# Will this change to a Trainium2 kernel pass its check?

The kernel runs 3 model parts in a row (t5enc, olmod, granited) on the 8 cores of one Trainium2 chip. It is written with Tile and Bass and kept as a source tree under src/, which a build step joins into one file. The check builds it, runs it in the instruction-level simulator with the race detector on, and compares the outputs with a reference. The source before the change passes.

## The change

~~~diff
--- a/src/schedule.py
+++ b/src/schedule.py
@@ -22,9 +22,9 @@
     F01 X2 F02 F03 X3 F04 O4 O5 X4 X5
 """
 FEED_FORWARD = """
-    sent load_down olmod.allocate olmod.load_qkv olmod.load_keys:12 olmod.rows
-    L1 G:0,2 C:2,3 G:2,4 C:4,5 G:4,5 olmod.load_values:1 L2 L3 G:5,7 J0 D0 part:0,0 sent L4 L5 G:7,9 first_rows sent
-    part:0,1 J1 olmod.masks G:9,11 olmod.keys:0 J2 G:11,13 olmod.load_values:5 olmod.keys:1 J3 I0 olmod.x
+    sent olmod.allocate olmod.load_qkv olmod.load_keys:12 olmod.rows
+    L1 G:0,2 C:2,3 G:2,4 C:4,5 G:4,5 olmod.load_values:1 J0 D0 part:0,0 sent L2 L3 G:5,7 L4 L5 G:7,8 first_rows sent
+    part:0,1 J1 olmod.masks G:8,11 olmod.keys:0 J2 G:11,13 olmod.load_values:5 olmod.keys:1 J3 I0 olmod.x
     olmod.turn_x olmod.keys:2 olmod.rotation olmod.queries olmod.keys:3 olmod.squares sent olmod.gain olmod.keys:4
     J4 olmod.keys:5 olmod.new_values olmod.load_values:10 olmod.no_tokens olmod.place_values J5 olmod.keys:6
     olmod.rotate olmod.tables olmod.keys:7,8 olmod.norm_qk olmod.keys:9 olmod.place_qk olmod.keys:10,11
--- a/src/t5enc/loads.py
+++ b/src/t5enc/loads.py
@@ -27,13 +27,10 @@
         L.w_o, ins["w_o"][:, :].rearrange("(r p j) n -> p r j n", p=P, j=2),
         L.w_o[:].rearrange("p (r j) n -> p r j n", j=2),
     )
-    s.run("t5_ffn", [
-        w_o,
-        *(hidden(L, n, m, name) for n in range(len(SLICES)) for m, name in enumerate(("w_gate", "w_up"))),
-    ])
-def down(L):
-    w = by_tile(L.ins["w_down"])
-    L.stream.run("t5_down", [Load(L.w_d, w[:, j, :], L.w_d[:, j, :], hold=1, lanes=5, piece=2048) for j in range(NF)])
+    w_d = by_tile(ins["w_down"])
+    down = [Load(L.w_d, w_d[:, j, :], L.w_d[:, j, :], piece=1024) for j in range(NF)]
+    first, second, last = ([hidden(L, n, m, name) for m, name in enumerate(("w_gate", "w_up"))] for n in range(3))
+    s.run("t5_ffn", [w_o, *first, *second, *down, *last])
 def hidden(L, n, m, name):
     lo, hi = SLICES[n]
     return Load(L.w_gu[n], by_tile(L.ins[name])[:, :, span(lo, hi - lo)], L.w_gu[n][:, m])
--- a/src/t5enc/steps.py
+++ b/src/t5enc/steps.py
@@ -98,7 +98,6 @@
     return {
         "F": lambda ij: up(*divmod(ij, 10)),
         "C": columns,
-        "load_down": lambda: loads.down(L),
         "sent": lambda: L.stream.payload_sent(),
         "L": lambda i: stats.ffn_row(L, i),
         "G": lambda n, m: ffn.ffn_unit(L, ORDER[n:m]),
~~~

## Review

The diff moves the w_down loads from their own stream run into t5_ffn, drops hold and lanes, and reorders FEED_FORWARD. How are the loads declared in src/t5enc/loads.py, from the hunk, what does SLICES feed, and what did the hold and lanes of w_down stand beside?

~~~text
$ cat -n src/t5enc/loads.py | sed -n '1,60p'
1	from concourse import bass
2	from src.common.base import P
3	from src.common.layout import by_block, by_tile, span
4	from src.common.stream import Load
5	from src.t5enc.config import DC, HALF, HEADS, NB, NF, NT, SLICES, STRIP
6	def x_tile(L, i):
7	    return Load(L.x[i], L.ins["x"][i * P : (i + 1) * P, :])
8	def w_halves(L, name, which):
9	    src = by_block(L.ins[name][:, :], HALF)
10	    w = L.w_qkv[which]
11	    return [Load(w, src[h], w[:, span(h, 1, HALF), :]) for h in range(2)]
12	def first(L):
13	    s, (low, high) = L.stream, w_halves(L, "w_k", 1)
14	    gains = L.ins["g_a"][:].rearrange("(h p j) -> p h j", p=P, j=HALF)
15	    s.vectors("t5_gain", [(L.g_a, L.g_a[:].rearrange("p (h j) -> p h j", j=HALF), gains)])
16	    s.run("t5_x01", [x_tile(L, 0), x_tile(L, 1)])
17	    s.plain(low)
18	    s.run("t5_x2", [x_tile(L, 2)])
19	    s.plain(high)
20	def rest(L):
21	    s, ins = L.stream, L.ins
22	    s.run("t5_x35", [*(x_tile(L, i) for i in range(3, NT)), *w_halves(L, "w_q", 0), *w_halves(L, "w_v", 2)])
23	    strips = [Load(L.bias[h], bass.AP(ins["pos_bias"], h * NB, [[1, P], [1, STRIP]])) for h in range(HEADS)]
24	    with L.nc.allow_non_contiguous_dma(reason="256 gains, 2 per partition"):
25	        s.run("t5_bias", [*strips, Load(L.g_m, ins["g_m"][:].rearrange("(m p) -> p m", p=P))])
26	    w_o = Load(
27	        L.w_o, ins["w_o"][:, :].rearrange("(r p j) n -> p r j n", p=P, j=2),
28	        L.w_o[:].rearrange("p (r j) n -> p r j n", j=2),
29	    )
30	    s.run("t5_ffn", [
31	        w_o,
32	        *(hidden(L, n, m, name) for n in range(len(SLICES)) for m, name in enumerate(("w_gate", "w_up"))),
33	    ])
34	def down(L):
35	    w = by_tile(L.ins["w_down"])
36	    L.stream.run("t5_down", [Load(L.w_d, w[:, j, :], L.w_d[:, j, :], hold=1, lanes=5, piece=2048) for j in range(NF)])
37	def hidden(L, n, m, name):
38	    lo, hi = SLICES[n]
39	    return Load(L.w_gu[n], by_tile(L.ins[name])[:, :, span(lo, hi - lo)], L.w_gu[n][:, m])
40	def residual(L):
41	    x = L.ins["x"][:, :].rearrange("(i p) n -> p i n", p=P)
42	    L.stream.own(L.xs[:], x[:, :, bass.ds(L.kit.rank * DC, DC)])
~~~

The lines showed rest() builds t5_ffn from w_o plus hidden() for each of SLICES, and down() runs t5_down with hold=1, lanes=5, piece=2048. Load comes from src/common/stream.py by the import on line 4, and the stream likely does too. What do hold, lanes and piece do there, and what does run wait for and increment?

~~~text
$ cat -n src/common/stream.py | sed -n '1,80p'
1	from contextlib import nullcontext
2	from typing import Any, NamedTuple
3	class Load(NamedTuple):
4	    tile: Any
5	    src: Any
6	    part: Any = None
7	    piece: int | None = None
8	    hold: int = 0
9	    lanes: int = 0
10	class Stream:
11	    LANES = 10
12	    def __init__(self, tc):
13	        self.tc, self.nc = tc, tc.nc
14	        self.ring = [tc.alloc_semaphore(f"lane{n}") for n in range(self.LANES)]
15	        self.lanes, self.lane = self.LANES, -1
16	        self.payloads = tc.alloc_semaphore("payloads")
17	        self.log = []
18	    def run(self, name, loads):
19	        count, done, moves = [0] * self.LANES, {}, []
20	        for load in loads:
21	            self.lanes = load.lanes or self.lanes
22	            lane = self.lane = (self.lane + 1) % self.lanes
23	            moves.append((load, self.ring[lane], count[lane]))
24	            count[lane] += 16
25	            done.setdefault((self.ring[lane], count[lane]), []).append(load.tile)
26	        with self.tc.tile_critical(name=name, done=done) as section:
27	            for load, sem, before in moves:
28	                self._start(load, sem, before)
29	        self.log.append(section.name)
30	    def _start(self, load, sem, before):
31	        sp = self.nc.sync
32	        if load.hold:
33	            sp.wait_ge(self.payloads, load.hold)
34	        if before:
35	            sp.wait_ge(sem, before)
36	        out = load.tile[:] if load.part is None else load.part
37	        kw = {} if load.piece is None else {"max_dma_last_dim": load.piece}
38	        sp.dma_start(out=out, in_=load.src, **kw).then_inc(sem, 16)
39	    def plain(self, *loads):
40	        for load in loads:
41	            kw = {} if load.piece is None else {"max_dma_last_dim": load.piece}
42	            self.log.append(self.nc.sync.dma_start(out=load.part, in_=load.src, **kw).ins.name)
43	    def payload_sent(self):
44	        self.nc.gpsimd.nop().then_inc(self.payloads, 1)
45	    def vectors(self, name, moves, scattered=None):
46	        nc, sem = self.nc, self.tc.alloc_semaphore(name)
47	        tiles = list({id(t): t for t, _, _ in moves}.values())
48	        short = nc.allow_non_contiguous_dma(reason=scattered) if scattered else nullcontext()
49	        with short, self.tc.tile_critical(name=name, done={(sem, 16 * len(moves)): tiles}) as section:
50	            for _, part, src in moves:
51	                nc.scalar.dma_start(out=part, in_=src).then_inc(sem, 16)
52	        self.log.append(section.name)
53	    def own(self, out, src):
54	        self.log.append(self.nc.gpsimd.dma_start(out=out, in_=src).ins.name)
~~~

Line 21 keeps self.lanes from one load to the next run, so lanes=5 outlives t5_down; lines 32-35 make SP wait on payloads and on a lane count local to the run. The w_gu loads use SLICES and the w_d loads use NF, both from src/t5enc/config.py, imported on line 5. What sizes and slices are they?

~~~text
$ cat -n src/t5enc/config.py | sed -n '1,60p'
1	from src.common.base import EVERY, N_CORES, P
2	T, D, FF = 768, 2048, 5120
3	NT = T // P
4	HEADS, DH = 4, 64
5	DC = D // N_CORES
6	FC = FF // N_CORES
7	KT_D = D // P
8	HALF = KT_D // 2
9	NF = FC // P
10	RMS_EPS = 1e-6
11	NB = 2 * T - 1
12	STRIP = T + (NT - 1) * P
13	N_SN, N_PB, N_PT = 2, 4, 8
14	N_XY = 3
15	N_HID = 5
16	NEXT = 48
17	DVE_ONLY = (1,)
18	SLICES = ((0, 2), (2, 4), (4, 5))
19	ORDER = [(1, j) for j in range(NF)] + [(i, j) for j in range(NF) for i in range(2, NT)]
20	SSQ_GROUPS = ((0,), (1,), (2, 3), (4, 5))
21	SPEC = {
22	    "w_q": (None, EVERY),
23	    "w_k": (None, EVERY),
24	    "w_v": (None, EVERY),
25	    "pos_bias": (EVERY, None),
26	    "w_o": (None, EVERY),
27	    "g_m": (EVERY,),
28	    "w_gate": (None, EVERY),
29	    "w_up": (None, EVERY),
30	    "w_down": (EVERY, None),
31	}
~~~

The ring and the lane that Stream keeps carry over to later runs, and w_d and w_gu need their place in memory. The names w_d, w_gu, hold, lanes and SLICES come from the hunk in loads.py. Where in src/ are w_d, w_gu, lanes, hold, SLICES, payload and load log used?

~~~text
$ grep -rnE 'w_d\b|w_gu|lanes=|hold=|SLICES|payload|stream\.log|\.run\(|ORDER\b|tile_critical' src
src/olmod/down.py:3:from src.common.exchange import SLICES
src/olmod/down.py:36:    L.ex.scatter("z", L.z_all[:], L.z_mine[:], SLICES)
src/olmod/down.py:37:    L.stream.payload_sent()
src/olmod/down.py:55:    L.stream.payload_sent()
src/olmod/attn.py:57:    L.stream.payload_sent()
src/olmod/loads.py:17:    L.stream.run("olmod_qkv", [
src/olmod/loads.py:18:        Load(t, src, piece=PIECE, lanes=LANES, hold=QKV_HOLDS.get(n, 0)) for n, (t, src) in enumerate(zip(L.wqkv, srcs))
src/olmod/loads.py:26:        loads.append(Load(t, flat[:, n, :], hold=holds.get(n, 0), **how))
src/olmod/loads.py:27:    L.stream.run(f"olmod_{name}{upto}", loads)
src/olmod/loads.py:29:    cached(L, L.kc, "k_past", L.at_keys, upto, KEY_HOLDS, dict(lanes=LANES, piece=PIECE))
src/olmod/loads.py:31:    cached(L, L.vc, "v_past", L.at_values, upto, {}, dict(lanes=LANES, piece=PIECE))
src/olmod/loads.py:34:    L.stream.run("olmod_wo", [Load(L.wo, by_partition(L.ins["w_o"]), piece=PIECE)])
src/olmod/loads.py:42:        loads.append(Load(t, src, piece=PIECE, hold=GATE_UP_HOLDS.get(n, 0), lanes=LANES))
src/olmod/loads.py:43:    L.stream.run(f"olmod_gate_up{upto}", loads)
src/olmod/loads.py:66:    L.stream.run("olmod_down", [
src/olmod/loads.py:67:        Load(t, src, piece=piece, hold=DOWN_HOLDS.get(k, 0)) for k, (t, src, piece) in islice(L.down_order, n)
src/olmod/residual.py:24:    L.stream.payload_sent()
src/schedule.py:74:        see_all(kit.tc, kit.nc.sync, kit.stream.log, ex.log)
src/common/section.py:7:        return self.tc.tile_critical(name=self.name, done=done)
src/common/stream.py:16:        self.payloads = tc.alloc_semaphore("payloads")
src/common/stream.py:26:        with self.tc.tile_critical(name=name, done=done) as section:
src/common/stream.py:33:            sp.wait_ge(self.payloads, load.hold)
src/common/stream.py:43:    def payload_sent(self):
src/common/stream.py:44:        self.nc.gpsimd.nop().then_inc(self.payloads, 1)
src/common/stream.py:49:        with short, self.tc.tile_critical(name=name, done={(sem, 16 * len(moves)): tiles}) as section:
src/common/exchange.py:9:SLICES = "R p (S f) -> S p R f"
src/common/exchange.py:34:    def arrive(self, key, aps, hold=False):
src/common/exchange.py:44:        return lambda: self.forget_own_send(key, self.arrive(key, [dst], hold=True))
src/granited/mlp.py:29:    L.stream.payload_sent()
src/granited/attn.py:65:    L.stream.payload_sent()
src/granited/loads.py:43:            when = dict(hold=HOLDS.get(n, 0), lanes=LANES.get(n, 0))
src/granited/loads.py:46:    L.stream.run(f"granited_{l}_{upto}", loads)
src/granited/residual.py:8:ORDER = [(which, l) for l in range(LAYERS) for which in (1, 0)]
src/granited/residual.py:17:    which, l = ORDER[n]
src/granited/residual.py:36:    L.stream.payload_sent()
src/granited/residual.py:47:    if L.sent < len(ORDER) - 1:
src/t5enc/down.py:3:from src.common.exchange import SLICES
src/t5enc/down.py:13:            hid, w = L.hid[i % N_HID][:, span(j, 1)], L.w_d[:, j, span(q, 1, WIDE)]
src/t5enc/down.py:20:    L.ex.scatter(("part", i, half), part_view(L, i)[rows], src, SLICES)
src/t5enc/down.py:40:    L.ex.arrive(("out", 0), [out_view(L)], hold=True)
(62 lines in all)
~~~

With NF=5, ORDER opens with row 1 over j=0..4, so of the G units 0 to 4 only unit 4 falls in SLICES entry 2, the last. Where w_d and w_gu lie was cut from the 62 lines. The grep named src/schedule.py line 74. What order do its lists give and how are steps run?

~~~text
$ cat -n src/schedule.py | sed -n '1,80p'
1	from src.common.handover import keep_rows
2	from src.common.order import see_all
3	from src.common.script import Runner
4	from src.granited import steps as granited
5	from src.granited.config import B as GRANITED_ROWS
6	from src.olmod import steps as olmod
7	from src.olmod.config import B as OLMOD_ROWS
8	from src.t5enc import plan
9	from src.t5enc import steps as t5enc
10	START = """
11	    B6 T0 U0 B1 T1 U1 B1 K0 T2 R0 K1 E0 R1 U2 E1 T3 K2 R2 E2 U3 T4 K3 R3 U4 E3 T5 K4 R4 K5 E4 U5
12	    R5 E5 Q0 V0
13	"""
14	ATTENTION = """
15	    S0 Q2 S1 Q1 P0 V5 S2 V1 P1 V4 S3 V3 P2 S4 V2 P3 S5 A0 Q3 A1 N0 P4 M0 A2 P5 S6 Q4 S7 A3 N1
16	    Q5 P6 M1 S8 A4 Y0 P7 A5 S9 N2 O0 P8 A6 X0 S10 H1 A7 M2 N3 P9 S11 O1
17	"""
18	LAST_ATTENTION = """
19	    A8 M3 A9 N4 P10 Y3 P11 X1 M4 A10 A11 F00 N5 O2 O3 M5
20	"""
21	FIRST_HIDDEN = """
22	    F01 X2 F02 F03 X3 F04 O4 O5 X4 X5
23	"""
24	FEED_FORWARD = """
25	    sent load_down olmod.allocate olmod.load_qkv olmod.load_keys:12 olmod.rows
26	    L1 G:0,2 C:2,3 G:2,4 C:4,5 G:4,5 olmod.load_values:1 L2 L3 G:5,7 J0 D0 part:0,0 sent L4 L5 G:7,9 first_rows sent
27	    part:0,1 J1 olmod.masks G:9,11 olmod.keys:0 J2 G:11,13 olmod.load_values:5 olmod.keys:1 J3 I0 olmod.x
28	    olmod.turn_x olmod.keys:2 olmod.rotation olmod.queries olmod.keys:3 olmod.squares sent olmod.gain olmod.keys:4
29	    J4 olmod.keys:5 olmod.new_values olmod.load_values:10 olmod.no_tokens olmod.place_values J5 olmod.keys:6
30	    olmod.rotate olmod.tables olmod.keys:7,8 olmod.norm_qk olmod.keys:9 olmod.place_qk olmod.keys:10,11
31	    olmod.scores olmod.load_values:12 olmod.late
32	"""
33	OLMOD = """
34	    load_output load_gate_up:4 softmax t5enc.D:1,0,2 weights values:0,10 t5enc.Z0 t5enc.D:1,2,4 values:10,12
35	    load_gate_up:16 mix t5enc.part:1 t5enc.G:13,17 granited.allocate output t5enc.G:17,21 load_down:6 norm_y t5enc.G:21,22
36	    residual t5enc.G:22,25 residual_rows t5enc.Z1 hidden granited.load_early down t5enc.D2
37	    granited.load_gate_up:0,3 granited.vectors granited.constants granited.keys:0,0,1,2 settle sum t5enc.part:2
38	    granited.own_gains granited.open_x
39	"""
40	GRANITED = """
41	    load_gate_up:0,7 load:0 t5enc.D3 t5enc.part:3 keys:0,3 olmod.norm first_x rope
42	    olmod.result:0 project:0 olmod.result:1 x attend:0 t5enc.Z2 t5enc.D4 load_x out:0 t5enc.Z3 t5enc.D5 mlp:0
43	    load_gate_up:1,7 tables idle:10 down:0 load:1 next:1 keys:1,0,1,2,3 idle:4 project:1 heard t5enc.part:4 t5enc.part:5
44	    attend:1 idle:16 out:1 t5enc.Z4 idle:16
45	    mlp:1 t5enc.Z5 load_gate_up:2,7 tables idle:10 down:1 load:2 next:2 t5enc.rows keys:2,0,1,2,3 idle:4 project:2
46	    attend:2 t5enc.W0 t5enc.W1 t5enc.W2 t5enc.W3 t5enc.W4 t5enc.W5 idle:9 out:2 idle:9 mlp:2 idle:9 down:2
47	"""
48	def program(kit, t5, ol, gr):
49	    ex, arena = kit.ex, kit.arena
50	    run = Runner({
51	        "t5enc": t5enc.steps(t5),
52	        "olmod": olmod.steps(ol) | {"x": lambda: keep_rows(kit.nc, plan.out_rows(t5, OLMOD_ROWS), ol.xn[:])},
53	        "granited": granited.steps(gr) | {"x": lambda: granited.take_x(gr, ol.res[0:GRANITED_ROWS, :])},
54	    })
55	    t5enc.open_layer(t5)
56	    ol.ss_all, gr.before = plan.next_landing(t5, 2 * OLMOD_ROWS), ol
57	    olmod.open_layer(ol)
58	    run("t5enc", START)
59	    t5enc.late_constants(t5)
60	    with ex.block(plan.block(t5)):
61	        plan.attention_banks(t5)
62	        run("t5enc", ATTENTION)
63	        t5.ring = arena.banks("t5enc last attention")
64	        run("t5enc", LAST_ATTENTION)
65	        t5.ring = arena.banks("t5enc first hidden")
66	        run("t5enc", FIRST_HIDDEN)
67	        t5.ring, t5.down_ring, t5.sums_ring = (arena.banks(f"t5enc {n}") for n in ("ffn", "down", "sums"))
68	        run("t5enc", FEED_FORWARD)
69	    t5.ring, t5.down_ring = arena.banks("t5enc late"), arena.banks("t5enc last")
70	    with ex.block(olmod.block(ol, plan.late_landings(t5), 2)):
71	        run("olmod", OLMOD)
72	    with ex.block(granited.block(gr, plan.late_landings(t5), 4)):
73	        run("granited", GRANITED)
74	        see_all(kit.tc, kit.nc.sync, kit.stream.log, ex.log)
75	        run("granited", "finish")
~~~

Line 36 of src/t5enc/loads.py and line 13 of src/t5enc/down.py use w_d, but its placement was not printed. The names w_d and w_gu come from the hunk. Where under src/t5enc are w_d, w_gu, w_o and hid placed and read?

~~~text
$ grep -rnE 'w_d\b|w_gu|w_o\b|\bhid\b|loads\.' src/t5enc
src/t5enc/down.py:13:            hid, w = L.hid[i % N_HID][:, span(j, 1)], L.w_d[:, j, span(q, 1, WIDE)]
src/t5enc/down.py:14:            L.nc.tensor.matmul(bank[:], hid, w, start=j == 0, stop=j == NF - 1)
src/t5enc/config.py:26:    "w_o": (None, EVERY),
src/t5enc/plan.py:34:    L.w_gu = [weights(f"w_gu{lo}", [2, KT_D, (hi - lo) * P]) for lo, hi in SLICES]
src/t5enc/plan.py:35:    L.w_d = down("w_d", [NF, D])
src/t5enc/plan.py:41:    L.w_o = z("w_o", [KT_D, DC])
src/t5enc/plan.py:60:    L.hid = [z(f"hid{n}", [NF * P]) for n in range(N_HID)]
src/t5enc/plan.py:90:    return L.w_gu[n][:, half, k, (j - SLICES[n][0]) * P : (j + 1 - SLICES[n][0]) * P]
src/t5enc/steps.py:13:    loads.first(L)
src/t5enc/steps.py:23:    loads.rest(L)
src/t5enc/steps.py:29:    loads.residual(L)
src/t5enc/steps.py:101:        "load_down": lambda: loads.down(L),
src/t5enc/ffn.py:23:    return times(L.nc, L.hid[i % N_HID][:, j * P : (j + 1) * P], g[:], gu[:, P : 2 * P])
src/t5enc/ffn.py:38:        pe=[*(L.w_gu[n] for n in sorted(slices)), *(L.xy[i] for i in sorted(tiles))],
src/t5enc/ffn.py:41:        mul=[*L.gu[:n], *L.gl[:n], *(L.hid[i % N_HID] for i in sorted(tiles))],
src/t5enc/loads.py:26:    w_o = Load(
src/t5enc/loads.py:27:        L.w_o, ins["w_o"][:, :].rearrange("(r p j) n -> p r j n", p=P, j=2),
src/t5enc/loads.py:28:        L.w_o[:].rearrange("p (r j) n -> p r j n", j=2),
src/t5enc/loads.py:31:        w_o,
src/t5enc/loads.py:36:    L.stream.run("t5_down", [Load(L.w_d, w[:, j, :], L.w_d[:, j, :], hold=1, lanes=5, piece=2048) for j in range(NF)])
src/t5enc/loads.py:39:    return Load(L.w_gu[n], by_tile(L.ins[name])[:, :, span(lo, hi - lo)], L.w_gu[n][:, m])
src/t5enc/wo.py:17:        pairs = [(L.w_o[:, k, cols], mix[:, k // 2, span(k % 2, 1)]) for k in range(KT_D)]
~~~

Lines 34-60 of src/t5enc/plan.py place w_gu, w_d, w_o and hid. N_HID is 5, so by line 23 of ffn.py rows 0 and 5 share hid[0]; ORDER index 8 is (5,0), and D0 stands ahead of it both before and after. What zones hold w_d and w_gu?

~~~text
$ cat -n src/t5enc/plan.py | sed -n '14,93p'
14	LAND = 24 * KIB
15	SN_O = 0
16	PB_O = SN_O + N_SN * T * 4
17	PT_O = PB_O + N_PB * T * 2
18	JUNK_O = PT_O
19	SCRATCH = PT_O + N_PT * T * 2
20	def allocate(L):
21	    a = L.arena
22	    L.all_rows = L.nc.dram_tensor("t5_rows", [T, D], BF16)[:, :]
23	    e, f = a.zone("e"), a.zone("f")
24	    L.land, L.scratch = e("land", [LAND // 2]), f("scratch", [SCRATCH // 2])
25	    L.at_k = e.next
26	    w_k, w_q, w_v = (e(name, [KT_D, DC]) for name in ("w_k", "w_q", "w_v"))
27	    L.w_qkv = [w_q, w_k, w_v]
28	    L.xt, L.xyraw = cut(L.land, 0, [KT_D, T]), cut(L.land, XYRAW_O, [2, T])
29	    L.junk = cut(L.scratch, JUNK_O, [D])
30	    x, xy = a.zone("b"), a.zone("b")
31	    L.x = [x(f"x{i}", [D]) for i in range(NT)]
32	    L.xy = [xy(f"xy{i}", [16 * P]) for i in range(NT)]
33	    weights, down = a.zone("d"), a.zone("c")
34	    L.w_gu = [weights(f"w_gu{lo}", [2, KT_D, (hi - lo) * P]) for lo, hi in SLICES]
35	    L.w_d = down("w_d", [NF, D])
36	    attention(L, a.zone("a"))
37	    strips, ffn = a.zone("g"), a.zone("g")
38	    L.bias = [strips(f"bias{h}", [STRIP]) for h in range(HEADS)]
39	    feed_forward(L, ffn, a.zone("h"))
40	def attention(L, z):
41	    L.w_o = z("w_o", [KT_D, DC])
42	    L.qt, L.kt = z("qt", [2, T]), z("kt", [2, T])
43	    L.rb = z("rb", [T], F32)
44	    L.xs, L.xres = z("xs", [NT, DC]), z("xres", [2, T])
45	    L.mixq = [z(f"mixq{n}", [DC]) for n in range(2)]
46	    L.mixt = [z(f"mixt{n}", [2 * P]) for n in range(2)]
47	    L.xyp = [z(f"xyp{n}", [2 * P]) for n in range(N_XY)]
48	    L.sq = [z(f"sq{n}", [2 * P]) for n in range(N_XY)]
49	    L.ssqcol = [z(f"ssqcol{n}", [32]) for n in range(2)]
50	    L.ssqrow = [z(f"ssqrow{n}", [32 * len(group)]) for n, group in enumerate(SSQ_GROUPS)]
51	    L.v = z("v", [NT, HEADS, DH + 1])
52	    L.flip = z("flip", [P])
53	    L.g_a, L.g_af, L.g_m = z("g_a", [KT_D]), z("g_af", [KT_D], F32), z("g_m", [2])
54	    L.ssx, L.rstd, L.split = z("ssx", [NT], F32), z("rstd", [NT], F32), z("split", [NT, 2])
55	    L.nmax = z("nmax", [2 * 2 * NT], F32)
56	    L.rinv = z("rinv", [NT, HEADS], F32)
57	    z.next = z.hi - 32
58	    L.mhalf = z("mhalf", [1], F32)
59	def feed_forward(L, z, sums):
60	    L.hid = [z(f"hid{n}", [NF * P]) for n in range(N_HID)]
61	    L.gu = [z(f"gu{n}", [2 * P]) for n in range(3)]
62	    L.gl = [z(f"gl{n}", [P]) for n in range(3)]
63	    L.rb2 = [z(f"rb2_{n}", [P], F32) for n in range(N_HID)]
64	    L.sst = cut(L.land, SST_O, [2, 8, 32])
65	    L.sum, L.mine0 = cut(L.land, SUM_O, [DC], F32), cut(L.land, SST_O, [DC])
66	    L.ssq = [sums(f"ssq_in{n}", [8 * 32 * len(group)]) for n, group in enumerate(SSQ_GROUPS)]
67	    L.ssq2, L.rstd2, L.split2 = sums("ssq2", [NT, 8], F32), sums("rstd2", [NT], F32), sums("split2", [NT, 2])
68	def attention_banks(L):
69	    a = L.arena
70	    L.pt_bank, (L.o_bank,), L.s = a.fixed("t5enc exps"), a.fixed("t5enc products"), a.fixed("t5enc scores", 1024)
71	    L.ring = a.banks("t5enc attention")
72	def block(L):
73	    L.mix01 = L.arena.tile("mix01", [P, 2 * 8 * 2 * P], BF16, L.at_k)
74	    free = [L.land[:, LAND // 2 - 16 :], L.mix01[:]]
75	    return Block([*free, *(t[:] for t in (*L.xy, *L.ssq))], 2 * NT + len(SSQ_GROUPS) + 4)
76	def next_landing(L, n):
77	    return cut(L.ssq[0], 0, [n], F32)[0:N_CORES]
78	def late_landings(L):
79	    return [L.land[:, XYRAW_O // 2 : XYRAW_O // 2 + 16], L.all_rows]
80	def mix_view(L, i):
81	    return cut(L.mix01, 4 * KIB * i, [8, 2 * P]) if i < 2 else cut(L.land, MIX_O + 4 * KIB * (i - 2), [8, 2 * P])
82	def xy_view(L, i):
83	    return L.xy[i][:].rearrange("p (r c) -> p r c", r=8)
84	def part_view(L, i):
85	    return cut(L.land, PART_O + 4 * KIB * (i % 2), [8, DC])
86	def part_out(L, i):
87	    return cut(L.land, SEND_O + 4 * KIB * (i % 2), [8, DC])
88	def weights_of(L, half, k, j):
89	    n = j // 2
90	    return L.w_gu[n][:, half, k, (j - SLICES[n][0]) * P : (j + 1 - SLICES[n][0]) * P]
91	def out_view(L):
92	    return L.xy[0][0:NEXT, :].rearrange("p (r c) -> p r c", r=8)
93	def out_rank0(L):
~~~

The hunk in FEED_FORWARD moves L2 and L3 behind D0 and splits G at 8. Lines 23, 38 and 41 of src/t5enc/ffn.py came from the grep for w_gu and hid. Which tiles, counts and waits does a G unit carry, and does any count depend on how units are grouped?

~~~text
$ cat -n src/t5enc/ffn.py | sed -n '1,66p'
1	from src.common.base import ACTF, P
2	from src.common.evacuate import times
3	from src.common.matmul import accumulate
4	from src.t5enc.config import KT_D, N_HID, NF
5	from src.t5enc.plan import weights_of, xy_view
6	N_BANKS = 3
7	def gate_and_up(L, i, j, bank):
8	    xy = xy_view(L, i)
9	    for half in range(2):
10	        pairs = [(weights_of(L, half, k, j), xy[:, k // 2, k % 2 * P : (k % 2 + 1) * P]) for k in range(KT_D)]
11	        last = accumulate(L.nc, bank[:, half * P : (half + 1) * P], pairs)
12	    return last
13	def scale(L, gu, bank, rb2):
14	    return times(
15	        L.nc,
16	        gu[:].rearrange("p (h t) -> p h t", h=2),
17	        bank[:, 0 : 2 * P].rearrange("p (h t) -> p h t", h=2),
18	        rb2[:].unsqueeze(1).broadcast_to([P, 2, P]),
19	    )
20	def gelu(L, g, gu):
21	    return L.nc.scalar.activation(out=g[:], in_=gu[:, 0:P], func=ACTF.Gelu_apprx_tanh)
22	def multiply(L, i, j, g, gu):
23	    return times(L.nc, L.hid[i % N_HID][:, j * P : (j + 1) * P], g[:], gu[:, P : 2 * P])
24	def ffn_up(L, i, j):
25	    bank = L.ring.bank()
26	    gate_and_up(L, i, j, bank)
27	    n = NF * i + j
28	    gu, g = L.gu[n % 3], L.gl[n % 3]
29	    def activate():
30	        scale(L, gu, bank, L.rb2[i % N_HID])
31	        gelu(L, g, gu)
32	    return activate, lambda: multiply(L, i, j, g, gu)
33	def ffn_unit(L, todo):
34	    nc, n, c = L.nc, len(todo), L.ffn_counters
35	    banks = [L.ring.bank() for _ in range(min(n, N_BANKS, len(L.ring.places)))]
36	    tiles, slices = {i for i, j in todo}, {j // 2 for i, j in todo}
37	    done = dict(
38	        pe=[*(L.w_gu[n] for n in sorted(slices)), *(L.xy[i] for i in sorted(tiles))],
39	        dve=[*banks, *(L.rb2[i % N_HID] for i in sorted(tiles))],
40	        act=[],
41	        mul=[*L.gu[:n], *L.gl[:n], *(L.hid[i % N_HID] for i in sorted(tiles))],
42	    )
43	    with c.section(**{name: {n: whole} for name, whole in done.items()}):
44	        for k, (i, j) in enumerate(todo):
45	            if k >= len(banks):
46	                c.wait(nc.tensor, "dve", k - len(banks) + 1)
47	            c.step(gate_and_up(L, i, j, banks[k % len(banks)]), "pe")
48	        for k in range(n + 1):
49	            if k < n:
50	                gu = L.gu[k % 3]
51	                if k >= 3:
52	                    c.wait(nc.vector, "mul", k - 2)
53	                c.wait(nc.vector, "pe", k + 1)
54	                c.step(scale(L, gu, banks[k % len(banks)], L.rb2[todo[k][0] % N_HID]), "dve")
55	                c.wait(nc.scalar, "dve", k + 1)
56	                c.step(gelu(L, L.gl[k % 3], gu), "act")
57	            if k > 0:
58	                c.wait(nc.vector, "act", k)
59	                m = k - 1
60	                c.step(multiply(L, *todo[m], L.gl[m % 3], L.gu[m % 3]), "mul")
~~~

Lines 23-39 of plan.py put w_d in zone c, w_gu in d, scratch in f and land in e; whether c shares bytes with f was not shown. Lines 35-43 of ffn.py list the tiles of all units of one G step for one section. Where do the zones and the t5enc bank lists get their offsets?

~~~text
$ grep -rnE 'def zone|zone\("[cf]"\)|^ *"?[a-h]"?\s*[:=] ?\(?[0-9A-Z]|ZONE|"t5enc (ffn|down|sums|first|last)|zones' src
src/olmod/attn.py:17:    a = L.mask_a[:].rearrange("p s i -> p (s i)")
src/olmod/attn.py:19:        b = L.mask_b[:, :4] if k < 4 else L.mask_b[:, 4:]
src/olmod/attn.py:31:        e = L.e[:, 512 * k : 512 * k + (512 if k < 4 else 128)]
src/olmod/plan.py:42:    a = L.arena.tile
src/olmod/plan.py:47:    a = L.arena
src/olmod/plan.py:66:    L.diag = a.tile("diag", [B, B], BF16, a.zones["h"][0] + DIAG)
src/olmod/plan.py:78:    a = L.arena
src/olmod/plan.py:79:    columns, z, over = a.zone("a"), a.zone("f"), a.zone("f")
src/schedule.py:63:        t5.ring = arena.banks("t5enc last attention")
src/schedule.py:65:        t5.ring = arena.banks("t5enc first hidden")
src/schedule.py:69:    t5.ring, t5.down_ring = arena.banks("t5enc late"), arena.banks("t5enc last")
src/common/arena.py:3:from src.common.memory import ALIGN, BANK, BANKS, ZONES
src/common/arena.py:7:        self.zones, at = {}, 0
src/common/arena.py:8:        for name, size in ZONES:
src/common/arena.py:9:            assert size % ALIGN == 0 or name == ZONES[-1][0], name
src/common/arena.py:10:            self.zones[name] = (at, at + size)
src/common/arena.py:15:    def zone(self, name, skip=0):
src/common/arena.py:16:        lo, hi = self.zones[name]
src/common/memory.py:2:ZONES = (
src/common/memory.py:20:    "t5enc last attention": (4, 5, 6, 7, 3),
src/common/memory.py:21:    "t5enc first hidden": (0, 1, 2, 3, 4, 5, 6, 7),
src/common/memory.py:22:    "t5enc ffn": (0, 1, 2),
src/common/memory.py:23:    "t5enc sums": (3,),
src/common/memory.py:24:    "t5enc down": (5, 6, 7),
src/common/memory.py:31:    "t5enc last": (5, 6, 7, 4),
src/granited/plan.py:9:    d.next = L.arena.zones["d"][0] + 2 * SLOT
src/t5enc/plan.py:21:    a = L.arena
src/t5enc/plan.py:23:    e, f = a.zone("e"), a.zone("f")
src/t5enc/plan.py:33:    weights, down = a.zone("d"), a.zone("c")
src/t5enc/plan.py:69:    a = L.arena
~~~

Line 10 of arena.py gives each zone its own range, so c and f differ unless a zone overruns. Lines 80-87 of plan.py put mix rows from 2 on and part landings in one tile, land. Part:0,0 now goes out before L2 and L3; do PART_O, MIX_O, SST_O overlap, and which steps send or hear?

~~~text
$ grep -rnE '[A-Z0-9]_O = |XYRAW_O =|scatter|arrive|rb2\[|mix_view\(|sst\b|part_view\(|part_out\(|def ffn_row|ex\.[a-z_]+\(|"(L|J|D|part|O|M|H|X|Y)":|ssq\[' src/t5enc
src/t5enc/down.py:15:        out = part_out(L, i)[:, span(q, 1, WIDE // DC), :]
src/t5enc/down.py:19:    src = part_out(L, i)[rows].rearrange("p s c -> p (s c)")
src/t5enc/down.py:20:    L.ex.scatter(("part", i, half), part_view(L, i)[rows], src, SLICES)
src/t5enc/down.py:34:    L.ex.send(("out", 0), out_view(L), L.mine0[rows])
src/t5enc/down.py:36:    parts, x, y = part_view(L, i)[rows], out_slot(L, i)[rows], L.sum[rows]
src/t5enc/down.py:39:def arrive_out(L):
src/t5enc/down.py:40:    L.ex.arrive(("out", 0), [out_view(L)], hold=True)
src/t5enc/stats.py:15:    L.nc.vector.transpose(L.sst[:, i % 2], ssq_view(L, i))
src/t5enc/stats.py:18:    part = L.sst[:, lo : lo + tiles, :, 0]
src/t5enc/stats.py:25:def ffn_row(L, i):
src/t5enc/stats.py:26:    row_broadcast(L, L.split2[:, i, :], L.rb2[i % N_HID][:])
src/t5enc/plan.py:7:MIX_O = 0
src/t5enc/plan.py:8:PART_O = 0
src/t5enc/plan.py:9:SEND_O = 8 * KIB
src/t5enc/plan.py:10:XYRAW_O = 16 * KIB
src/t5enc/plan.py:11:SUM_O = 19 * KIB
src/t5enc/plan.py:12:ROWS_O = 20 * KIB
src/t5enc/plan.py:13:SST_O = ROWS_O + NT * DC * 2
src/t5enc/plan.py:15:SN_O = 0
src/t5enc/plan.py:16:PB_O = SN_O + N_SN * T * 4
src/t5enc/plan.py:17:PT_O = PB_O + N_PB * T * 2
src/t5enc/plan.py:18:JUNK_O = PT_O
src/t5enc/plan.py:64:    L.sst = cut(L.land, SST_O, [2, 8, 32])
src/t5enc/plan.py:77:    return cut(L.ssq[0], 0, [n], F32)[0:N_CORES]
src/t5enc/plan.py:80:def mix_view(L, i):
src/t5enc/plan.py:84:def part_view(L, i):
src/t5enc/plan.py:86:def part_out(L, i):
src/t5enc/plan.py:105:    view = L.ssq[n][:].rearrange("p (r k c) -> p r k c", r=8, c=32)
src/t5enc/steps.py:26:        L.nc.gpsimd.memset(ssq[:], 0.0)
src/t5enc/steps.py:58:    def arrive_mix(i, hold=False):
src/t5enc/steps.py:59:        L.ex.arrive(("mix", i), [plan.mix_view(L, i)], hold)
src/t5enc/steps.py:62:        L.ex.send(("mix", i), plan.mix_view(L, i), L.mixt[i % 2][:])
src/t5enc/steps.py:64:            arrive_mix(i)
src/t5enc/steps.py:70:        "M": mix,
src/t5enc/steps.py:71:        "H": lambda i: arrive_mix(i, hold=True),
src/t5enc/steps.py:72:        "Y": lambda i: wo.residual_t(L, i),
src/t5enc/steps.py:75:        "O": lambda i: wo.project_o(L, i),
src/t5enc/steps.py:76:        "X": lambda i: wo.send_xy(L, i),
src/t5enc/steps.py:103:        "L": lambda i: stats.ffn_row(L, i),
src/t5enc/steps.py:105:        "D": lambda i, *banks: down.down(L, i, *banks),
(53 lines in all)
~~~

Overlap is shown: MIX_O and PART_O are both 0, so by lines 81 and 85 part:0,0 lands on the peers' mix rows 2 (bytes 0 to 4 KiB of land), read by their O2. L2 and G:5,7 no longer stand ahead. Does C in steps.py hear the peers' row 2 and 3 sums before D0?

~~~text
$ cat -n src/t5enc/steps.py | sed -n '54,122p'
54	        attn.softmax(L, u)
55	    def transposes(u):
56	        attn.transpose_p(L, u, 0)
57	        attn.transpose_p(L, u, 1)
58	    def arrive_mix(i, hold=False):
59	        L.ex.arrive(("mix", i), [plan.mix_view(L, i)], hold)
60	    def mix(i):
61	        attn.transpose_mix(L, i)
62	        L.ex.send(("mix", i), plan.mix_view(L, i), L.mixt[i % 2][:])
63	        if i != 1:
64	            arrive_mix(i)
65	    return {
66	        "S": unit,
67	        "P": transposes,
68	        "A": lambda u: attn.attend(L, u),
69	        "N": lambda i: attn.normalize(L, i),
70	        "M": mix,
71	        "H": lambda i: arrive_mix(i, hold=True),
72	        "Y": lambda i: wo.residual_t(L, i),
73	        "V": lambda b: qkv.project_v(L, b)(),
74	        "Q": lambda i: qkv.project_qk(L, 0, i)(),
75	        "O": lambda i: wo.project_o(L, i),
76	        "X": lambda i: wo.send_xy(L, i),
77	    }
78	def feed_forward_steps(L):
79	    later = [lambda: None]
80	    def up(i, j):
81	        if j == 0:
82	            stats.ffn_columns(L, 0)
83	            stats.ffn_stats(L, 0)
84	        activate, gate = ffn.ffn_up(L, i, j)
85	        if j == 0:
86	            stats.ffn_row(L, 0)
87	        later.pop()()
88	        activate()
89	        later.append(gate)
90	        if j == 2:
91	            columns(1)
92	        if j == NF - 1:
93	            later.pop()()
94	    def columns(*tiles):
95	        for i in tiles:
96	            stats.ffn_columns(L, i)
97	        stats.ffn_stats(L, tiles[0], len(tiles))
98	    return {
99	        "F": lambda ij: up(*divmod(ij, 10)),
100	        "C": columns,
101	        "load_down": lambda: loads.down(L),
102	        "sent": lambda: L.stream.payload_sent(),
103	        "L": lambda i: stats.ffn_row(L, i),
104	        "G": lambda n, m: ffn.ffn_unit(L, ORDER[n:m]),
105	        "D": lambda i, *banks: down.down(L, i, *banks),
106	        "part": lambda i, *half: down.send(L, i, *half),
107	        "first_rows": lambda: down.first_rows(L),
108	        "J": lambda i: down.residual(L, i),
109	        "Z": lambda i, *part: down.total(L, i, *part),
110	        "I": lambda i: down.arrive_out(L),
111	        "rows": lambda: down.send_rows(L),
112	        "W": lambda i, *n: down.store_out(L, i, *n),
113	    }
114	def steps(L):
115	    return start_steps(L) | attention_steps(L) | feed_forward_steps(L)
~~~

For the order of the list, lines 94-97 of steps.py answer yes: C:2,3 calls ffn_columns on rows 2 and 3, and C stands ahead of D0 in the new list, while L is just ffn_row. Does D0's evacuation, which feeds the scatter, run on an engine behind C in down.py and stats.py?

~~~text
$ grep -rnE 'nc\.(vector|scalar|gpsimd)|evacuat|spread|copy|ssq_view|def (down|send|ffn|row|residual|total|columns)|split2|times\(|DVE_ONLY|down_ring|sums_ring|L\.sst|flip' src/t5enc
src/t5enc/down.py:2:from src.common.evacuate import copier
src/t5enc/down.py:6:from src.t5enc.config import D, DC, DVE_ONLY, N_HID, NEXT, NF
src/t5enc/down.py:9:def down(L, i, lo=0, hi=D // WIDE):
src/t5enc/down.py:11:        bank = (L.ring if i in DVE_ONLY else L.down_ring).bank()
src/t5enc/down.py:16:        copier(L.nc, 0 if i in DVE_ONLY else q + 1)(out, bank[:].rearrange("p (s c) -> p s c", c=DC))
src/t5enc/down.py:17:def send(L, i, half=None):
src/t5enc/down.py:21:def residual(L, i):
src/t5enc/down.py:22:    bank = L.sums_ring.bank()
src/t5enc/down.py:28:    L.nc.scalar.copy(out_slot(L, i), bank[:, 0:DC])
src/t5enc/down.py:29:def total(L, i, lo=0, hi=8):
src/t5enc/down.py:38:        L.nc.vector.tensor_tensor(out if r == 7 else y, y if r else x, parts[:, r, :], ALU.add)
src/t5enc/down.py:41:def send_rows(L):
src/t5enc/stats.py:5:from src.t5enc.plan import ssq_view
src/t5enc/stats.py:9:        two_summands(L.nc.gpsimd, split[:, :, 0], split[:, :, 1], rstd)
src/t5enc/stats.py:10:def row_broadcast(L, split, out_row):
src/t5enc/stats.py:13:    L.nc.vector.tensor_copy(out_row, bank[:, 0:P])
src/t5enc/stats.py:14:def ffn_columns(L, i):
src/t5enc/stats.py:15:    L.nc.vector.transpose(L.sst[:, i % 2], ssq_view(L, i))
src/t5enc/stats.py:16:def ffn_stats(L, i, tiles=1):
src/t5enc/stats.py:18:    part = L.sst[:, lo : lo + tiles, :, 0]
src/t5enc/stats.py:22:        L.nc.gpsimd.tensor_tensor(total, part[:, :, 0:n], part[:, :, n : 2 * n], ALU.add)
src/t5enc/stats.py:24:    rstd_of(L, part[:, :, 0], L.rstd2[:, i : i + tiles], L.split2[:, i : i + tiles, :])
src/t5enc/stats.py:25:def ffn_row(L, i):
src/t5enc/stats.py:26:    row_broadcast(L, L.split2[:, i, :], L.rb2[i % N_HID][:])
src/t5enc/config.py:17:DVE_ONLY = (1,)
src/t5enc/attn.py:3:from src.common.evacuate import times, transposed
src/t5enc/attn.py:48:    times(L.nc, mix, o[:, :, 0:DH], rinv.broadcast_to([P, HEADS, DH]))
src/t5enc/attn.py:51:    transposed(L.nc, L.mixt[i % 2][:], every(L.mixq[i % 2], 2), L.flip[:], (blocks(view, 2), view))
src/t5enc/plan.py:52:    L.flip = z("flip", [P])
src/t5enc/plan.py:64:    L.sst = cut(L.land, SST_O, [2, 8, 32])
src/t5enc/plan.py:67:    L.ssq2, L.rstd2, L.split2 = sums("ssq2", [NT, 8], F32), sums("rstd2", [NT], F32), sums("split2", [NT, 2])
src/t5enc/plan.py:103:def ssq_view(L, i):
src/t5enc/steps.py:15:    nc.scalar.activation(out=L.junk[:, 0:1], in_=L.const.zeros[:, 0:1], func=ACTF.Exp)
src/t5enc/steps.py:17:    nc.gpsimd.memset(L.mhalf[:], -0.5)
src/t5enc/steps.py:18:    L.kit.rank = nc.gpsimd.partition_id()
src/t5enc/steps.py:20:        nc.vector.memset(col[:], 0.0)
src/t5enc/steps.py:21:    nc.vector.memset(L.v[:, :, :, DH : DH + 1], 1.0)
src/t5enc/steps.py:22:    nc.vector.tensor_copy(L.g_af[:], L.g_a[:])
src/t5enc/steps.py:26:        L.nc.gpsimd.memset(ssq[:], 0.0)
src/t5enc/steps.py:27:    reversal(L.nc, L.flip[:])
(65 lines in all)
~~~

The grep answers that line 16 of down.py evacuates D0 through copier with q + 1, whose engines were not printed, while line 15 of stats.py puts C's transposes on DVE and ffn.py lines 53-56 make DVE wait for PE and ACT for DVE within a G section. Bytes 0 to 4 KiB of land weigh most. Does the changed kernel pass its check?

## Verdict

1. The change loads w_d inside t5_ffn without hold, before the last w_gu slice, and puts J0, D0, part:0,0 ahead of L2, L3, G:5,7.
2. Landing: MIX_O and PART_O are 0, so part:0,0 lands on the peers' mix row 2. G:5,7 and L2 stood before it. C:2,3 is still listed before it; by steps.py 94-97 and stats.py 15 it reads rows 2 and 3 of ssq on DVE, though no printed line makes D0's copies wait for that. G:2,4 and G:4,5 follow; ffn.py 53-56 make ACT's gelu wait for DVE's scale. D0's copies likely run on those two engines, so the send likely stays behind the peers' O2.
3. hid: rows 0 and 5 share hid[0]. ORDER[8] is (5,0), now in G:8,11, after D0. L2 to L5 each still precede their row's first unit, so rb2 is written.
4. G:8,11 has three units, three banks and three gu and gl tiles: no slot is short.
5. Lanes: earlier runs start 2+1+7+5=15 loads, so t5_ffn takes lanes 5-9, 0-4, 5, 6. Its last two loads wait for 16 on lanes 5 and 6, met by w_o and the first gate load. SP has no payload wait there, so no cycle appears.
6. w_d alone takes zone c by zone() in t5enc. Sizes in memory.py, fixed-offset tiles and Tile's semaphore resets were not read: open, likely harmless. The weighed outcome is a pass.

Forecast: passes.

## The check

~~~text
tile_stack_t5enc_olmod_granited.py: 50 modules, 2306 lines
Relative error of output 0 in the simulator: 4.475e-03
Relative error of output 1 in the simulator: 6.726e-03
Relative error of output 2 in the simulator: 7.566e-03
1 passed
~~~

## What the pass rests on

The check passed, with relative errors up to 7.566e-03. The order of C:2,3 ahead of part:0,0 looks like the choice that keeps the peers' mix row 2 whole. From the call L.ex.scatter in down.py line 20: what does scatter itself wait for in src/common/exchange.py?

~~~text
$ cat -n src/common/exchange.py | sed -n '1,75p'
1	from contextlib import contextmanager
2	from typing import NamedTuple
3	from concourse import mybir
4	from src.common.base import ENG, GROUPS
5	from src.common.order import forget
6	from src.common.routes import per_core
7	SLOTS = "R p f -> S p R f"
8	ONE_ROW = "R p f -> S (R p) f"
9	SLICES = "R p (S f) -> S p R f"
10	class Block(NamedTuple):
11	    landings: list
12	    exchanges: int
13	class Exchange:
14	    def __init__(self, tc):
15	        self.tc, self.nc, self.cc = tc, tc.nc, None
16	        self.log = []
17	        self.sent = {}
18	    @contextmanager
19	    def block(self, b):
20	        with self.tc.collective(replica_groups=GROUPS, shared_outs=b.landings, sems=b.exchanges) as self.cc:
21	            self.sem, self.owed, self.sent = {}, {}, dict(self.sent)
22	            yield self
23	            assert len(self.sem) == b.exchanges
24	        self.cc = None
25	    def _sem(self, key):
26	        if key not in self.sem:
27	            self.sem[key] = self.cc.sems[len(self.sem)]
28	        return self.sem[key]
29	    def send(self, key, dst, src, pattern=SLOTS, how="repeat"):
30	        inc = self.cc.remote_dma_broadcast_einops(dst, src, remote_sem=self._sem(key), **{how: pattern})
31	        self.owed[key] = self.owed.get(key, 0) + inc
32	        self.sent.setdefault(key, []).append(self.cc.last_trigger)
33	        self.log.append(self.cc.last_trigger.ins.name)
34	    def arrive(self, key, aps, hold=False):
35	        mark = self.cc.wait_inc(self.sem[key], self.owed[key], acquire=aps, block_collective=hold)
36	        self.log.append(mark.ins.name)
37	        return mark
38	    def gather(self, key, dst, src, pattern=SLOTS):
39	        self.send(key, dst, src, pattern)
40	        self._arrive_alone(key, dst)
41	        return dst
42	    def gather_later(self, key, dst, src, pattern=SLOTS):
43	        self.send(key, dst, src, pattern)
44	        return lambda: self.forget_own_send(key, self.arrive(key, [dst], hold=True))
45	    def scatter(self, key, dst, src, pattern):
46	        self.send(key, dst, src, pattern, how="rearrange")
47	        self._arrive_alone(key, dst)
48	    def _arrive_alone(self, key, dst):
49	        self.nc.gpsimd.nop()
50	        self.forget_own_send(key, self.arrive(key, [dst]))
51	    def received(self, key):
52	        return lambda inst: self.forget_own_send(key, inst)
53	    def to_rank0(self, key, place, src, acquire=()):
54	        sem = self._sem(key)
55	        for rank, target, masks in per_core(self.tc, ENG.Pool):
56	            self.cc.remote_dma(
57	                place(rank), src, remote_sem=sem, pid=target.pnc, routing_id=target.rid, dma_engine_mask=masks[rank]
58	            )
59	            if rank == 0:
60	                self.cc.wait_inc(sem, sum(m.bit_count() for m in masks), acquire=list(acquire))
61	    def forget_own_send(self, key, inst):
62	        for trigger in self.sent[key]:
63	            forget(
64	                self.tc, inst, trigger, "the arrivals cover this core's own block",
65	                query=mybir.DependencyQuery.ANY_SYNC,
66	            )
67	    def settle(self, *sources):
68	        for t in sources:
69	            self.nc.gpsimd.memset(t[0:1, 0:1], 0.0)
~~~

The check's pass does not tell which wait orders part:0,0 behind the peers' O2. Exchange lines 34 and 44 printed earlier show arrive with hold. Which lines of lib/concourse/tile.py describe wait_inc, acquire and the instructions that wait for arrivals?

~~~text
$ grep -rnE 'def wait_inc|acquire|def block_collective|arrival' lib/concourse/tile.py
(library or docs, not printed)
~~~

Lines 29-33 and 45-50 of exchange.py show scatter sends with no wait of its own on the peers' readers; the arrive follows the send. Which later instructions wait for announced arrivals?

~~~text
$ cat -n lib/concourse/tile.py | sed -n '727,800p'
(library or docs, not printed)
~~~

The sends of xy and ssq by X in steps.py line 76 reach wo.send_xy, and C:2,3 reads rows 2 and 3 of ssq. Which keys, sources and arrivals does send_xy in src/t5enc/wo.py announce for rows 2 to 5?

~~~text
$ cat -n src/t5enc/wo.py | sed -n '1,70p'
1	from src.common.base import ALU, BF16, P
2	from src.common.evacuate import scaled, transposed
3	from src.common.layout import blocks, span
4	from src.common.matmul import accumulate
5	from src.common.norms import squares
6	from src.t5enc.config import KT_D, N_XY, NT, SSQ_GROUPS
7	from src.t5enc.plan import mix_view, ssq_group, xy_view
8	def residual_t(L, i):
9	    view = L.ring.bank()[:].bitcast(BF16)
10	    columns = [L.xs[:, i + k, span(m, 1)] for m in range(2) for k in range(3)]
11	    bank = blocks(view, 6), view[:, 0 : 6 * P].rearrange("p (m t) -> p m t", m=2)
12	    transposed(L.nc, L.xres[:, :, span(i, 3)], columns, L.const.ident[:], bank)
13	def project_o(L, i):
14	    bank, mix = L.ring.bank(), mix_view(L, i)
15	    for m in range(2):
16	        cols = span(m, 1)
17	        pairs = [(L.w_o[:, k, cols], mix[:, k // 2, span(k % 2, 1)]) for k in range(KT_D)]
18	        accumulate(L.nc, bank[:, cols], pairs)
19	    xy = L.xyraw[:, :, span(i, 1)]
20	    y = bank[:, 0 : 2 * P].rearrange("p (m t) -> p m t", m=2)
21	    L.nc.vector.tensor_tensor(xy, y, L.xres[:, :, span(i, 1)], ALU.add)
22	    pay = L.xyp[i % N_XY]
23	    for m in range(2):
24	        scaled(L.nc, pay[:, span(m, 1)], xy[:, m, :], L.g_m[:, m : m + 1])
25	    squares(L.nc, L.sq[i % N_XY][:].rearrange("p (m t) -> p m t", m=2), xy)
26	def send_xy(L, i):
27	    nc, ex = L.nc, L.ex
28	    ex.send(("xy", i), xy_view(L, i), L.xyp[i % N_XY][:])
29	    ex.arrive(("xy", i), [L.xy[i][:]])
30	    sq = L.sq[i % N_XY]
31	    bank = L.ring.bank()
32	    ones = L.const.ones[:, 0:1]
33	    accumulate(nc, bank[:, 0:1], [(part, ones) for part in blocks(sq, 2)])
34	    n = ssq_group(i)
35	    col, rows, k = L.ssqcol[i % 2], L.ssqrow[n], SSQ_GROUPS[n].index(i)
36	    nc.vector.tensor_copy(col[:, 0:1], bank[:, 0:1])
37	    nc.vector.transpose(rows[:, 32 * k : 32 * k + 32], col[:])
38	    if i == SSQ_GROUPS[n][-1]:
39	        landing = L.ssq[n][:].rearrange("p (r c) -> p r c", r=8)
40	        ex.send(("ssq", n), landing[0:P:32], rows[0:P:32, :])
41	        ex.arrive(("ssq", n), [L.ssq[n][:]])
~~~

LAST_ATTENTION puts M5 behind O2, and O5 needs mix 5, so the landing of part:0,0 likely has a second guard. The hid[0] slot, by ffn.py 23 and down.py 13, rests on list order. What happens when D0 follows unit (5,0)?

Rows 0 and 5 share hid[0], since N_HID is 5 and ffn.py line 23 indexes by i % N_HID. D0 reads all five column blocks of row 0 there, and it is safe because it is listed ahead of ORDER[8], the unit (5,0). With G:7,9 ahead of D0, that unit overwrites block j=0 first. Tile then orders D0 behind the write to the same tile, so no race should appear; row 0's down projection simply uses one block of row 5, giving wrong values.

~~~diff
--- a/src/schedule.py
+++ b/src/schedule.py
@@ -23,8 +23,8 @@
 """
 FEED_FORWARD = """
     sent olmod.allocate olmod.load_qkv olmod.load_keys:12 olmod.rows
-    L1 G:0,2 C:2,3 G:2,4 C:4,5 G:4,5 olmod.load_values:1 J0 D0 part:0,0 sent L2 L3 G:5,7 L4 L5 G:7,8 first_rows sent
-    part:0,1 J1 olmod.masks G:8,11 olmod.keys:0 J2 G:11,13 olmod.load_values:5 olmod.keys:1 J3 I0 olmod.x
+    L1 G:0,2 C:2,3 G:2,4 C:4,5 G:4,5 olmod.load_values:1 L2 L3 G:5,7 L4 L5 G:7,9 J0 D0 part:0,0 sent first_rows sent
+    part:0,1 J1 olmod.masks G:9,11 olmod.keys:0 J2 G:11,13 olmod.load_values:5 olmod.keys:1 J3 I0 olmod.x
     olmod.turn_x olmod.keys:2 olmod.rotation olmod.queries olmod.keys:3 olmod.squares sent olmod.gain olmod.keys:4
     J4 olmod.keys:5 olmod.new_values olmod.load_values:10 olmod.no_tokens olmod.place_values J5 olmod.keys:6
     olmod.rotate olmod.tables olmod.keys:7,8 olmod.norm_qk olmod.keys:9 olmod.place_qk olmod.keys:10,11
~~~

Wrong values are likely: the build and the run should finish with no race reported, and the comparison should fail with a relative error far above the passing 4.475e-03 to 7.566e-03, likely already in output 0.

~~~text
tile_stack_t5enc_olmod_granited.py: 50 modules, 2306 lines
Relative error of output 0 in the simulator: 1.349e-01
Relative error of output 1 in the simulator: 4.071e-01
Relative error of output 2 in the simulator: 4.292e-01
E   AssertionError: relative error 1.349229e-01 > 2e-2 in output 0
E   assert 0.1349229344206828 < 0.02
1 failed
~~~

## Why

In src/t5enc/config.py N_HID is 5, so ffn.py line 23 puts rows 0 and 5 in one tile, hid[0], which down.py line 13 reads for D0. The changed FEED_FORWARD in src/schedule.py lists D0 ahead of G:8,11, whose first unit is (5,0), and the check passed. The try listed D0 behind G:7,9, which holds (5,0); it reported no race, but output 0 had a relative error of 1.349e-01 against a limit of 2e-2. J0, part:0,0 and a sent moved with D0, so D0 is not isolated. Nor do the runs show what keeps part:0,0 off the peers' mix row 2, or test the w_d loads alone. In these runs, the values held where D0 was listed before unit (5,0) and failed where it was listed after.

Read before the verdict: src/t5enc/loads.py:1-60, src/common/stream.py:1-80, src/t5enc/config.py:1-60, src/schedule.py:1-80, src/t5enc/plan.py:14-93, src/t5enc/ffn.py:1-66, src/t5enc/steps.py:54-122.
